# Will this change to a Trainium2 kernel pass its check?

The kernel runs 3 model parts in a row (pe, gru, lumina) on the 8 cores of one Trainium2 chip. It is written with Tile and Bass and kept as a source tree under src/, which a build step joins into one file. The check builds it, runs it in the instruction-level simulator with the race detector on, and compares the outputs with a reference. The source before the change passes.

## The change

~~~diff
--- a/src/pe/front.py
+++ b/src/pe/front.py
@@ -3,10 +3,10 @@
 from src.lumina import load as l_load
 from src.pe import attention, ln_a, load, proj, qkv
 from src.pe import config as c
-PE = """H12 T0 H3 T1 H2 B K0 T2 Q0 T3 V0 c0 c1 T4 c2 c3 T5 c4 c5 K1 k0 T6 Q1 q0 T7 V1 k1 T8 q1 T9 K2 k2
-        P0 V2 P1 V3 P2 Q2 P3 V4 q2 P4 h2 P5 h2"""
-ACT = "W T0 T1 B K0 D0 T2 Q0 D1 T3 V0 c0 c1 T4 c2 c3 T5 c4 c5 K1 T6 Q1 T7 V1 T8 T9 K2 V2 V3 Q2 V4"
-DVE = """S0 G0 S1 N0 G1 A W S2 N1 G2 S3 N2 G3 S4 N3 G4 S5 N4 G5 S6 N5 G6 S7 N6 G7 S8 N7 G8 S9 N8 G9 k0 q0 N9 k1 q1 k2
+PE = """H12 T0 H2 c0 c1 T1 c2 c3 c4 c5 B K0 T2 Q0 T3 V0 T4 T5 K1 k0 T6 Q1 q0 T7 V1 k1 T8 q1 T9 K2 k2
+        P0 Q2 P1 V2 P2 V3 q2 P3 V4 P4 h1 P5 h1"""
+ACT = "D0 D1 T0 T1 W c0 c1 T2 c2 c3 B K0 T3 c4 c5 Q0 V0 T4 T5 K1 T6 Q1 T7 V1 T8 T9 K2 Q2 V2 V3 V4"
+DVE = """S0 G0 S1 N0 G1 S2 N1 A W G2 S3 N2 G3 S4 N3 G4 S5 N4 G5 S6 N5 G6 S7 N6 G7 S8 N7 G8 S9 N8 G9 k0 q0 N9 k1 q1 k2
          M0 M1 M2 M3 q2 M4 M5"""
 UNIT = {"K": lambda g: 2 * g, "Q": lambda g: 2 * g + 1}
 def steps(order):
@@ -31,7 +31,7 @@
                 ln_a.biases(nc, a, t, s, stream, tk)
             elif op in "Hh":
                 s.vv.wait(nc.tensor, 5 if op == "h" else 0)
-                warm(nc, a, t, i, 6)
+                warm(nc, a, t, i, 6 if op == "h" else 1)
             elif op == "c":
                 qkv.table_block(nc, a, t, k, s, i)
             elif op == "P":
--- a/src/pe/ln_a.py
+++ b/src/pe/ln_a.py
@@ -10,11 +10,12 @@
     pe = nc.tensor
     for ticket in [tk["gb"][1]] + tk["w"] + [tk["bv"]]:
         stream.need(pe, ticket)
+    s.ht.wait(pe, 2)
     b_a = t["gb_a"][:, 1, :]
     for m in range(2):
         for ch in range(c.K):
-            pe.matmul(a.bank(7, 1, at=m), lhsT=t["wraw"][:, m, ch, :], rhs=b_a[:, ch : ch + 1], start=ch == 0, stop=ch == c.K - 1)
-    row = a.bank(7, 128, rows=slice(0, 1), at=64)
+            pe.matmul(a.bank(1, 1, at=m), lhsT=t["wraw"][:, m, ch, :], rhs=b_a[:, ch : ch + 1], start=ch == 0, stop=ch == c.K - 1)
+    row = a.bank(1, 128, rows=slice(0, 1), at=64)
     for ch in range(c.K):
         pe.matmul(row, lhsT=b_a[:, ch : ch + 1], rhs=t["wraw"][:, 2, ch, :], start=ch == 0, stop=False)
     s.bm.up(pe.matmul(row, lhsT=t["ones"][0:1, 0:1], rhs=t["bvraw"][:, :], start=False, stop=True))
@@ -23,8 +24,8 @@
         stream.need(nc.scalar, ticket)
     s.bm.wait(nc.scalar, 1)
     for m in range(2):
-        s.be.up(nc.scalar.activation(t["beff"][:, m : m + 1], a.bank(7, 1, at=m), AF.Identity, bias=t["bqk"][:, m : m + 1]))
-    s.be.up(nc.scalar.copy(t["bvrow"][:, :], a.bank(7, 128, rows=slice(0, 1), at=64)))
+        s.be.up(nc.scalar.activation(t["beff"][:, m : m + 1], a.bank(1, 1, at=m), AF.Identity, bias=t["bqk"][:, m : m + 1]))
+    s.be.up(nc.scalar.copy(t["bvrow"][:, :], a.bank(1, 128, rows=slice(0, 1), at=64)))
 def scale_weights(nc, t, s, stream, tk, eng, chunks):
     s.vec.wait(eng, 1)
     for ticket in tk["w"]:
@@ -53,6 +54,7 @@
 def transpose(nc, a, t, k, s, i):
     s.hr.wait(nc.tensor, i + 1)
     s.ht.wait(nc.tensor, i - 1)
+    s.be.wait(nc.tensor, 3 if i == 3 else 0)
     ps, h = a.bank_bf(i % 2), t[f"hrow{i % 3}"]
     for ch in range(c.K):
         last = nc.tensor.transpose(ps[:, 128 * ch : 128 * ch + 128], h[:, ch :: c.K], k.ident)
--- a/src/pe/qkv.py
+++ b/src/pe/qkv.py
@@ -22,18 +22,18 @@
 def table_block(nc, a, t, k, s, x):
     j, at, w, tile = block(x)
     s.cd.wait(nc.tensor, 2 * j + 2)
-    s.cs.wait(nc.tensor, x - 1)
     for n in range(w):
-        last = rope.transpose(nc, t["csdup"], j, tile + n, w, n, k.ident, a.bank(4 + x % 2, 128 * w))
+        last = rope.transpose(nc, t["csdup"], j, tile + n, w, n, k.ident, a.bank(2 + x, 128 * w))
     s.ct.up(last)
 def store_block(nc, a, t, s, x):
     j, at, w, _ = block(x)
     s.ct.wait(nc.scalar, x + 1)
-    s.cs.up(nc.scalar.copy(t[("cosT", "sinT")[j]][:, at : at + 128 * w], a.bank(4 + x % 2, 128 * w)))
+    s.cs.up(nc.scalar.copy(t[("cosT", "sinT")[j]][:, at : at + 128 * w], a.bank(2 + x, 128 * w)))
 def project(nc, a, t, s, m):
     col, at, n, _ = unit(m)
     s.ws.wait(nc.tensor, 8)
     s.ht.wait(nc.tensor, (at + n) // 128)
+    s.cs.wait(nc.tensor, m % 2 + 1)
     s.qb.wait(nc.tensor, m - 1)
     ps = a.bank(2 + m % 2, n)
     for ch in range(c.K):
@@ -66,6 +66,7 @@
     s.ws.wait(nc.tensor, 8)
     s.ht.wait(nc.tensor, 2 * v + 2)
     s.be.wait(nc.tensor, 3)
+    s.cs.wait(nc.tensor, v % 2 + 5)
     s.vv.wait(nc.tensor, v - 1)
     for i in range(2):
         ps = a.bank(6 + v % 2, 128, at=128 * i)
~~~

## Review

The diff rewrites the three order strings PE, ACT and DVE in src/pe/front.py and the operand of warm. Which op letter dispatches to which function on each engine, and what do the loops around the hunk at line 31 issue before and after these orders?

~~~text
$ cat -n src/pe/front.py | sed -n '1,80p'
1	from src.common.sems import sems
2	from src.common.warm import warm
3	from src.lumina import load as l_load
4	from src.pe import attention, ln_a, load, proj, qkv
5	from src.pe import config as c
6	PE = """H12 T0 H3 T1 H2 B K0 T2 Q0 T3 V0 c0 c1 T4 c2 c3 T5 c4 c5 K1 k0 T6 Q1 q0 T7 V1 k1 T8 q1 T9 K2 k2
7	        P0 V2 P1 V3 P2 Q2 P3 V4 q2 P4 h2 P5 h2"""
8	ACT = "W T0 T1 B K0 D0 T2 Q0 D1 T3 V0 c0 c1 T4 c2 c3 T5 c4 c5 K1 T6 Q1 T7 V1 T8 T9 K2 V2 V3 Q2 V4"
9	DVE = """S0 G0 S1 N0 G1 A W S2 N1 G2 S3 N2 G3 S4 N3 G4 S5 N4 G5 S6 N5 G6 S7 N6 G7 S8 N7 G8 S9 N8 G9 k0 q0 N9 k1 q1 k2
10	         M0 M1 M2 M3 q2 M4 M5"""
11	UNIT = {"K": lambda g: 2 * g, "Q": lambda g: 2 * g + 1}
12	def steps(order):
13	    for step in order.split():
14	        yield step[0], int(step[1:] or 0)
15	def section(tc, a, t, k, ins, stream):
16	    nc = tc.nc
17	    s = sems(tc, "pf", "vt vec bm be ws st ag ve rs hr tr ht cd ct cs pj qb rt t1 qc ro fr pv vv s mx nm nt st2 ex po ln rc nd pp wo fin")
18	    done = {}
19	    a.used.clear()
20	    with tc.tile_critical(name="pe_front", done=done):
21	        tk = load.first(nc, t, ins, stream)
22	        nc.scalar.preload_act_table_set("natural_log_exp_and_others")
23	        tk |= load.second(nc, t, ins, stream, tk)
24	        for i in range(c.TILES):
25	            ln_a.rstd(nc, t, k, s, i)
26	        qkv.frame(nc, t, s)
27	        for op, i in steps(PE):
28	            if op == "T":
29	                ln_a.transpose(nc, a, t, k, s, i)
30	            elif op == "B":
31	                ln_a.biases(nc, a, t, s, stream, tk)
32	            elif op in "Hh":
33	                s.vv.wait(nc.tensor, 5 if op == "h" else 0)
34	                warm(nc, a, t, i, 6)
35	            elif op == "c":
36	                qkv.table_block(nc, a, t, k, s, i)
37	            elif op == "P":
38	                attention.score_pair(nc, a, t, s, i)
39	            elif op == "V":
40	                qkv.values(nc, a, t, s, i)
41	            elif op in "KQ":
42	                qkv.project(nc, a, t, s, UNIT[op](i))
43	            else:
44	                qkv.rotate(nc, a, t, k, s, UNIT[op.upper()](i))
45	        for op, i in steps(ACT):
46	            if op == "D":
47	                qkv.duplicate(nc, t, s, stream, tk, i)
48	            elif op == "W":
49	                ln_a.scale_weights(nc, t, s, stream, tk, nc.scalar, range(3))
50	            elif op == "T":
51	                ln_a.evacuate(nc, a, t, s, i)
52	            elif op == "B":
53	                ln_a.store_biases(nc, a, t, s, stream, tk)
54	            elif op == "c":
55	                qkv.store_block(nc, a, t, s, i)
56	            elif op == "V":
57	                qkv.store_values(nc, a, t, s, i)
58	            else:
59	                qkv.add_bias(nc, a, t, s, UNIT[op](i))
60	        for op, i in steps(DVE):
61	            if op == "S":
62	                ln_a.stats(nc, t, s, stream, tk, i)
63	            elif op == "G":
64	                ln_a.aggregate(nc, t, s, i)
65	            elif op == "N":
66	                ln_a.normalize(nc, t, s, i)
67	            elif op == "M":
68	                attention.max_pair(nc, a, t, s, i)
69	            elif op == "A":
70	                ln_a.gain(nc, t, s, stream, tk)
71	            elif op == "W":
72	                ln_a.scale_weights(nc, t, s, stream, tk, nc.vector, range(3, 8))
73	            else:
74	                qkv.combine(nc, a, t, s, UNIT[op.upper()](i))
75	        attention.programs(nc, a, t, k, s)
76	        s.vv.wait(nc.sync, 5)
77	        s.ro.wait(nc.sync, 12)
78	        tk["w_down"] = load.down(nc, t, ins, stream, 1)
79	        tk |= l_load.modulation(nc, t, ins, stream)
80	        proj.fold_scale(nc, t, s, stream, tk)
~~~

front.py shows the dispatch: T is ln_a.transpose on PE and ln_a.evacuate on ACT, B is biases and store_biases, c is the table blocks, H and h are warm. The diff moves the biases to bank 1, which the transposes index by i % 2. Which waits and increments of ht, tr, bm and be in ln_a.py guard bank 1?

~~~text
$ cat -n src/pe/ln_a.py | sed -n '1,75p'
1	from concourse import mybir
2	from src.common import norm
3	from src.pe import config as c
4	AF = mybir.ActivationFunctionType
5	ALU = mybir.AluOpType
6	def gain(nc, t, s, stream, tk):
7	    stream.need(nc.vector, tk["gb"][0])
8	    s.vec.up(nc.vector.tensor_copy(t["gain"][:, :], t["gb_a"][:, 0, :]))
9	def biases(nc, a, t, s, stream, tk):
10	    pe = nc.tensor
11	    for ticket in [tk["gb"][1]] + tk["w"] + [tk["bv"]]:
12	        stream.need(pe, ticket)
13	    b_a = t["gb_a"][:, 1, :]
14	    for m in range(2):
15	        for ch in range(c.K):
16	            pe.matmul(a.bank(7, 1, at=m), lhsT=t["wraw"][:, m, ch, :], rhs=b_a[:, ch : ch + 1], start=ch == 0, stop=ch == c.K - 1)
17	    row = a.bank(7, 128, rows=slice(0, 1), at=64)
18	    for ch in range(c.K):
19	        pe.matmul(row, lhsT=b_a[:, ch : ch + 1], rhs=t["wraw"][:, 2, ch, :], start=ch == 0, stop=False)
20	    s.bm.up(pe.matmul(row, lhsT=t["ones"][0:1, 0:1], rhs=t["bvraw"][:, :], start=False, stop=True))
21	def store_biases(nc, a, t, s, stream, tk):
22	    for ticket in tk["bqk"]:
23	        stream.need(nc.scalar, ticket)
24	    s.bm.wait(nc.scalar, 1)
25	    for m in range(2):
26	        s.be.up(nc.scalar.activation(t["beff"][:, m : m + 1], a.bank(7, 1, at=m), AF.Identity, bias=t["bqk"][:, m : m + 1]))
27	    s.be.up(nc.scalar.copy(t["bvrow"][:, :], a.bank(7, 128, rows=slice(0, 1), at=64)))
28	def scale_weights(nc, t, s, stream, tk, eng, chunks):
29	    s.vec.wait(eng, 1)
30	    for ticket in tk["w"]:
31	        stream.need(eng, ticket)
32	    for ch in chunks:
33	        out, w, g = t["wqkv"][:, :, ch, :], t["wraw"][:, :, ch, :], t["gain"][:, ch : ch + 1]
34	        if eng is nc.scalar:
35	            s.ws.up(eng.activation(out, w, AF.Copy, scale=g))
36	        else:
37	            s.ws.up(eng.tensor_scalar(out, w, g, None, ALU.mult))
38	def stats(nc, t, s, stream, tk, i):
39	    stream.need(nc.vector, tk["x", i])
40	    raw = t["raw"][:, i % 2, :]
41	    for j in range(2):
42	        s.st.up(nc.vector.bn_stats(out=raw[:, 6 * j : 6 * j + 6], in_=t["x"][:, i, 512 * j : 512 * j + 512]))
43	def aggregate(nc, t, s, i):
44	    s.st.wait(nc.vector, 2 * i + 2)
45	    s.ag.up(nc.vector.bn_aggr(out=t["mv"][:, i, :], in_=t["raw"][:, i % 2, :]))
46	def rstd(nc, t, k, s, i):
47	    s.ag.wait(nc.gpsimd, i + 1)
48	    s.rs.up(norm.rstd(nc, t["mv"][:, i, 1:2], t["rs"][:, i : i + 1], k.mhalf[:, 0:1], c.EPS, s.ve))
49	def normalize(nc, t, s, i):
50	    s.rs.wait(nc.vector, i + 1)
51	    s.tr.wait(nc.vector, i - 2)
52	    s.hr.up(norm.normalize(nc, t[f"hrow{i % 3}"][:, :], t["x"][:, i, :], t["mv"][:, i, 0:1], t["rs"][:, i : i + 1]))
53	def transpose(nc, a, t, k, s, i):
54	    s.hr.wait(nc.tensor, i + 1)
55	    s.ht.wait(nc.tensor, i - 1)
56	    ps, h = a.bank_bf(i % 2), t[f"hrow{i % 3}"]
57	    for ch in range(c.K):
58	        last = nc.tensor.transpose(ps[:, 128 * ch : 128 * ch + 128], h[:, ch :: c.K], k.ident)
59	    s.tr.up(last)
60	def evacuate(nc, a, t, s, i):
61	    s.tr.wait(nc.scalar, i + 1)
62	    ps = a.bank_bf(i % 2).rearrange("p (c r) -> p c r", c=c.K)
63	    s.ht.up(nc.scalar.copy(t["hT"][:, :, 128 * i : 128 * i + 128], ps))
~~~

ln_a.py shows evacuate raising ht and store_biases raising be three times; the diff makes biases wait ht for 2 and transpose 3 wait be for 3. Still open are the table banks 2 to 7 against project, rotate, values and scores, and new queue orders. What do the qkv.py bodies wait on, and which banks do they use?

~~~text
$ cat -n src/pe/qkv.py | sed -n '1,80p'
1	from concourse import mybir
2	from src.common import rope
3	from src.pe import config as c
4	AF = mybir.ActivationFunctionType
5	ALU = mybir.AluOpType
6	def unit(m):
7	    at, n = c.GROUPS[m // 2]
8	    return (0 if m % 2 else 1), at, n, ("QA", "QB") if m % 2 else ("KA", "KB")
9	def frame(nc, t, s):
10	    s.rs.wait(nc.gpsimd, c.TILES)
11	    jobs = [(name, slice(half, half + 64), 0.0) for name, half in (("QA", 64), ("QB", 0), ("KA", 64), ("KB", 0))]
12	    for name, rows, value in jobs + [("KA", slice(64, 65), 1.0), ("KB", slice(0, 1), 1.0)]:
13	        s.fr.wait(nc.gpsimd, s.fr.n)
14	        s.fr.up(nc.gpsimd.memset(t[name][rows, :], value))
15	def duplicate(nc, t, s, stream, tk, j):
16	    for ticket in tk["cs"][3 * j : 3 * j + 3]:
17	        stream.need(nc.scalar, ticket)
18	    for h in range(2):
19	        s.cd.up(rope.duplicate(nc, t["csrow"], t["csdup"], c.TILES, j, h))
20	def block(x):
21	    return x // 3, *((0, 4, 0), (512, 4, 4), (1024, 2, 8))[x % 3]
22	def table_block(nc, a, t, k, s, x):
23	    j, at, w, tile = block(x)
24	    s.cd.wait(nc.tensor, 2 * j + 2)
25	    s.cs.wait(nc.tensor, x - 1)
26	    for n in range(w):
27	        last = rope.transpose(nc, t["csdup"], j, tile + n, w, n, k.ident, a.bank(4 + x % 2, 128 * w))
28	    s.ct.up(last)
29	def store_block(nc, a, t, s, x):
30	    j, at, w, _ = block(x)
31	    s.ct.wait(nc.scalar, x + 1)
32	    s.cs.up(nc.scalar.copy(t[("cosT", "sinT")[j]][:, at : at + 128 * w], a.bank(4 + x % 2, 128 * w)))
33	def project(nc, a, t, s, m):
34	    col, at, n, _ = unit(m)
35	    s.ws.wait(nc.tensor, 8)
36	    s.ht.wait(nc.tensor, (at + n) // 128)
37	    s.qb.wait(nc.tensor, m - 1)
38	    ps = a.bank(2 + m % 2, n)
39	    for ch in range(c.K):
40	        last = nc.tensor.matmul(ps, lhsT=t["wqkv"][:, col, ch, :], rhs=t["hT"][:, ch, at : at + n], start=ch == 0, stop=ch == c.K - 1)
41	    s.pj.up(last)
42	def add_bias(nc, a, t, s, m):
43	    col, at, n, _ = unit(m)
44	    s.be.wait(nc.scalar, 2)
45	    s.pj.wait(nc.scalar, m + 1)
46	    s.qb.up(nc.scalar.activation(t["qk0"][:, col, at : at + n], a.bank(2 + m % 2, n), AF.Identity, bias=t["beff"][:, col : col + 1]))
47	def rotate(nc, a, t, k, s, m):
48	    col, at, n, _ = unit(m)
49	    s.qb.wait(nc.tensor, m + 1)
50	    s.cs.wait(nc.tensor, 6)
51	    s.t1.wait(nc.tensor, m - 1)
52	    s.rt.up(nc.tensor.matmul(a.bank(4 + m % 2, n), lhsT=k.rot, rhs=t["qk0"][:, col, at : at + n], start=True, stop=True))
53	def combine(nc, a, t, s, m):
54	    col, at, n, names = unit(m)
55	    cols = slice(at, at + n)
56	    q, tmp = t["qk0"][:, col, cols], t["rope_tmp"][:, m % 2, 0:n]
57	    s.cs.wait(nc.vector, 6)
58	    s.rt.wait(nc.vector, m + 1)
59	    s.t1.up(nc.vector.tensor_tensor(out=tmp, in0=a.bank(4 + m % 2, n), in1=t["sinT"][:, cols], op=ALU.mult))
60	    s.qc.up(nc.vector.tensor_tensor(out=q, in0=q, in1=t["cosT"][:, cols], op=ALU.mult))
61	    s.qc.wait(nc.vector, m + 1)
62	    for h, name in enumerate(names):
63	        rows = slice(64 * h, 64 * h + 64)
64	        s.ro.up(nc.vector.tensor_tensor(out=t[name][rows, cols], in0=q[rows], in1=tmp[rows], op=ALU.add))
65	def values(nc, a, t, s, v):
66	    s.ws.wait(nc.tensor, 8)
67	    s.ht.wait(nc.tensor, 2 * v + 2)
68	    s.be.wait(nc.tensor, 3)
69	    s.vv.wait(nc.tensor, v - 1)
70	    for i in range(2):
71	        ps = a.bank(6 + v % 2, 128, at=128 * i)
72	        for ch in range(c.K):
73	            nc.tensor.matmul(ps, lhsT=t["hT"][:, ch, 128 * (2 * v + i) : 128 * (2 * v + i) + 128], rhs=t["wqkv"][:, 2, ch, :], start=ch == 0, stop=False)
74	        last = nc.tensor.matmul(ps, lhsT=t["ones"][0:1, :], rhs=t["bvrow"][:, :], start=False, stop=True)
75	    s.pv.up(last)
76	def store_values(nc, a, t, s, v):
77	    s.pv.wait(nc.scalar, v + 1)
78	    out = t["V"][:, 2 * v : 2 * v + 2, :].rearrange("p n (x d) -> p n x d", x=3)[:, :, 0::2, :]
79	    s.vv.up(nc.scalar.copy(out, a.bank(6 + v % 2, 256).rearrange("p (n x d) -> p n x d", n=2, x=2)))
~~~

qkv.py shows project on banks 2 and 3, rotate on 4 and 5 behind cs 6, values on 6 and 7, which answers the table banks against these three. The diff also moves Q2 ahead of P1 and values 2 and 3 later among the score pairs. Which banks and waits does score_pair use, and what does max_pair release?

~~~text
$ cat -n src/pe/attention.py | sed -n '1,80p'
1	from concourse import mybir
2	from src.common import attend
3	from src.pe import config as c
4	AF = mybir.ActivationFunctionType
5	BLOCKS = (512, 768, 1024, 0, 256)
6	Q, PER = 256, 5
7	CHUNKS = ((0, 512), (512, 512), (1024, 256))
8	SPREAD = ((1, 0), (1, 0), (1, 1), (1, 1), (0, 0))
9	AB = ("A", "B")
10	def head(h):
11	    return slice(64 * h, 64 * h + 64)
12	def tile(b, i):
13	    return BLOCKS[b] // 128 + i
14	def use(p):
15	    return 2 * p + p // 6
16	def score_pair(nc, a, t, s, p):
17	    b, i, (at, w) = p // 6, p % 6 // 3, CHUNKS[p % 3]
18	    u = use(p)
19	    s.mx.wait(nc.tensor, u - 1)
20	    s.ht.wait(nc.tensor, 10)
21	    s.qb.wait(nc.tensor, 5)
22	    s.ro.wait(nc.tensor, 12 if b else 10)
23	    q = slice(128 * tile(b, i), 128 * tile(b, i) + 128)
24	    for h, x in enumerate(AB):
25	        last = nc.tensor.matmul(a.bank((u + h) % 3, w), lhsT=t["Q" + x][head(h), q], rhs=t["K" + x][head(h), at : at + w], start=True, stop=True)
26	    s.s.up(last)
27	def max_pair(nc, a, t, s, p):
28	    s.s.wait(nc.vector, p + 1)
29	    i = p // 3
30	    for h in range(2):
31	        s.mx.up(attend.maxima(nc, a.bank((use(p) + h) % 3, CHUNKS[p % 3][1]), t["mx"][:, i % 2, h, p % 3 : p % 3 + 1]))
32	def negate(nc, t, s, i):
33	    s.mx.wait(nc.vector, use(3 * i + 2) + 2)
34	    s.nm.up(attend.negate(nc, t["mx"][:, i % 2, :, :], t["nmx"][:, tile(i // 2, i % 2), :]))
35	def turn_maxima(nc, a, t, k, s, b):
36	    u = use(6 * b + 5) + 2
37	    s.mx.wait(nc.tensor, u - 2)
38	    s.nm.wait(nc.tensor, 2 * b + 2)
39	    for i in range(2):
40	        for h in range(2):
41	            row = slice(64 - 64 * h, 65 - 64 * h)
42	            last = nc.tensor.transpose(a.bank_bf(u % 3, 128, rows=row, at=128 * i), t["nmx"][:, tile(b, i), h : h + 1], k.ident)
43	    s.nt.up(last)
44	def store_maxima(nc, a, t, s, b):
45	    u = use(6 * b + 5) + 2
46	    s.nt.wait(nc.vector, b + 1)
47	    s.fr.wait(nc.vector, 6)
48	    for h, x in enumerate(AB):
49	        row = slice(64 - 64 * h, 65 - 64 * h)
50	        last = nc.vector.tensor_copy(t["Q" + x][row, BLOCKS[b] : BLOCKS[b] + Q], a.bank_bf(u % 3, 256, rows=row))
51	    s.mx.up(last)
52	def scores(nc, a, t, s, n):
53	    b, pair = n // PER, 4 + 2 * (n % 2)
54	    s.mx.wait(nc.tensor, use(6 * b + 5) + 3)
55	    s.ex.wait(nc.tensor, n - 1)
56	    if n == 0:
57	        s.t1.wait(nc.tensor, 6)
58	        s.qb.wait(nc.tensor, 6)
59	        s.vv.wait(nc.tensor, 5)
60	        s.fr.wait(nc.tensor, 6)
61	    q = slice(BLOCKS[b], BLOCKS[b] + Q)
62	    for kt in range(2):
63	        j = 2 * (n % PER) + kt
64	        for h, x in enumerate(AB):
65	            last = nc.tensor.matmul(a.bank(pair + h, Q, at=Q * kt), lhsT=t["K" + x][:, 128 * j : 128 * j + 128], rhs=t["Q" + x][:, q], start=True, stop=True)
66	    s.st2.up(last)
67	def exponentials(nc, a, t, s, n):
68	    s.st2.wait(nc.scalar, n + 1)
69	    s.po.wait(nc.scalar, n - 2)
70	    s.ex.up(nc.scalar.activation(t["PT"][:, n % 3, :], a.bank(4 + 2 * (n % 2), 1024), AF.Exp, scale=c.SCALE))
71	def weigh(nc, a, t, s, n):
72	    b = n // PER
73	    s.ex.wait(nc.tensor, n + 1)
74	    if n % PER == 0:
75	        s.nd.wait(nc.tensor, 2 * b)
76	    for kt in range(2):
77	        j = 2 * (n % PER) + kt
78	        for h in range(2):
79	            last = nc.tensor.matmul(a.bank(3, Q, at=Q * h), lhsT=t["V"][:, j, 64 * h : 64 * h + 128], rhs=t["PT"][:, n % 3, 512 * h + Q * kt : 512 * h + Q * kt + Q],
80	                                    start=j == 0 and h == 0, stop=j == c.TILES - 1, skip_group_check=True)
~~~

attention.py shows score_pair on banks 0, 1 and 2 behind ht 10, qb 5 and mx, so Q2 in bank 3 does not meet it. Now ACT runs D0, D1 and the table copies earlier, D0 and D1 before the weight scaling and c0 to c3 before B. Where are csrow, csdup, cosT, sinT, wraw, bvraw and gb_a placed, and do any share bytes?

~~~text
$ grep -rnE 'csrow|csdup|cosT|sinT|wraw|bvraw|gb_a|"qk0"|rope_tmp|hrow' src
src/pe/plan.py:5:    "wraw": ("A", 40960, (128, 3, 8, 128), BF),
src/pe/plan.py:7:    "hrow0": ("A", 53248, (128, 1024), BF),
src/pe/plan.py:8:    "hrow1": ("A", 55296, (128, 1024), BF),
src/pe/plan.py:9:    "hrow2": ("D", 30720, (128, 1024), BF),
src/pe/plan.py:10:    "qk0": ("A", 57344, (128, 2, 1280), BF),
src/pe/plan.py:11:    "csrow": ("A", 62464, (128, 2, 10, 32), BF),
src/pe/plan.py:15:    "csdup": ("D", 19456, (128, 2, 10, 128), BF),
src/pe/plan.py:19:    "gb_a": ("D", 3424, (128, 2, 8), BF),
src/pe/plan.py:26:    "cosT": ("D", 4096, (128, 1280), BF),
src/pe/plan.py:27:    "sinT": ("D", 6656, (128, 1280), BF),
src/pe/plan.py:34:    "bvraw": ("D", 18432, (1, 128), BF),
src/pe/plan.py:35:    "rope_tmp": ("D", 32768, (128, 2, 512), BF),
src/pe/ln_a.py:8:    s.vec.up(nc.vector.tensor_copy(t["gain"][:, :], t["gb_a"][:, 0, :]))
src/pe/ln_a.py:13:    b_a = t["gb_a"][:, 1, :]
src/pe/ln_a.py:16:            pe.matmul(a.bank(7, 1, at=m), lhsT=t["wraw"][:, m, ch, :], rhs=b_a[:, ch : ch + 1], start=ch == 0, stop=ch == c.K - 1)
src/pe/ln_a.py:19:        pe.matmul(row, lhsT=b_a[:, ch : ch + 1], rhs=t["wraw"][:, 2, ch, :], start=ch == 0, stop=False)
src/pe/ln_a.py:20:    s.bm.up(pe.matmul(row, lhsT=t["ones"][0:1, 0:1], rhs=t["bvraw"][:, :], start=False, stop=True))
src/pe/ln_a.py:33:        out, w, g = t["wqkv"][:, :, ch, :], t["wraw"][:, :, ch, :], t["gain"][:, ch : ch + 1]
src/pe/ln_a.py:52:    s.hr.up(norm.normalize(nc, t[f"hrow{i % 3}"][:, :], t["x"][:, i, :], t["mv"][:, i, 0:1], t["rs"][:, i : i + 1]))
src/pe/ln_a.py:56:    ps, h = a.bank_bf(i % 2), t[f"hrow{i % 3}"]
src/pe/load.py:13:            k["w"] = [stream.load(sp, t["wraw"][:, m, :, :], ins[name].rearrange("(p j) n -> p j n", j=8)) for m, name in enumerate(("pe_w_q", "pe_w_k", "pe_w_v"))]
src/pe/load.py:14:    k["cs"] = [x for j, name in enumerate(("pe_cos", "pe_sin")) for x in rope.load(stream, act, ins[name], t["csrow"], j, ((0, 4), (512, 4), (1024, 2)))]
src/pe/load.py:16:    k["gb"] = [stream.load(pool, t["gb_a"][:, j, :], ins[name].rearrange("(p j) -> p j", j=8)) for j, name in enumerate(("pe_g_a", "pe_b_a"))]
src/pe/load.py:18:    k["bv"] = stream.load(pool, t["bvraw"][:, :], ins["pe_b_v"][:].partition_broadcast(1))
src/pe/qkv.py:19:        s.cd.up(rope.duplicate(nc, t["csrow"], t["csdup"], c.TILES, j, h))
src/pe/qkv.py:27:        last = rope.transpose(nc, t["csdup"], j, tile + n, w, n, k.ident, a.bank(4 + x % 2, 128 * w))
src/pe/qkv.py:32:    s.cs.up(nc.scalar.copy(t[("cosT", "sinT")[j]][:, at : at + 128 * w], a.bank(4 + x % 2, 128 * w)))
src/pe/qkv.py:46:    s.qb.up(nc.scalar.activation(t["qk0"][:, col, at : at + n], a.bank(2 + m % 2, n), AF.Identity, bias=t["beff"][:, col : col + 1]))
src/pe/qkv.py:52:    s.rt.up(nc.tensor.matmul(a.bank(4 + m % 2, n), lhsT=k.rot, rhs=t["qk0"][:, col, at : at + n], start=True, stop=True))
src/pe/qkv.py:56:    q, tmp = t["qk0"][:, col, cols], t["rope_tmp"][:, m % 2, 0:n]
src/pe/qkv.py:59:    s.t1.up(nc.vector.tensor_tensor(out=tmp, in0=a.bank(4 + m % 2, n), in1=t["sinT"][:, cols], op=ALU.mult))
src/pe/qkv.py:60:    s.qc.up(nc.vector.tensor_tensor(out=q, in0=q, in1=t["cosT"][:, cols], op=ALU.mult))
src/common/rope.py:3:def load(stream, queue, source, csrow, j, blocks):
src/common/rope.py:7:        tickets.append(stream.load(queue, csrow[:, j, tile : tile + w, :], src))
src/common/rope.py:10:def duplicate(nc, csrow, out, n, j, h):
src/common/rope.py:12:    return nc.scalar.copy(dst, csrow[:, j, :, :].unsqueeze(3).broadcast_to([128, n, 32, 2]))
src/lumina/plan.py:15:    "lwraw": ("D", 32768, (128, 12, 576), BF),
src/lumina/plan.py:26:    "lcsdup": ("B", 57344, (128, 2, 2, 128), BF),
src/lumina/fold.py:10:    raw, m0 = t["lwraw"], t["modb"]
src/lumina/fold.py:22:        nc.vector.tensor_scalar(out, t["lwraw"][:, q, :], s[:, 12 + q : 13 + q], None, ALU.mult)
(44 lines in all)
~~~

The plan offsets print csdup at D 19456, cosT at D 4096, sinT at D 6656, bvraw at D 18432 and csrow at A 62464; their neighbours did not all print. Which other tiles does src/pe/plan.py place around those bytes, and could earlier csdup, cosT or sinT writes meet one still being read?

~~~text
$ cat -n src/pe/plan.py | sed -n '1,60p'
1	from src.common.arena import BF, F32
2	PLAN = {
3	    "x": ("A", 0, (128, 10, 1024), BF),
4	    "hT": ("A", 20480, (128, 8, 1280), BF),
5	    "wraw": ("A", 40960, (128, 3, 8, 128), BF),
6	    "wqkv": ("A", 47104, (128, 3, 8, 128), BF),
7	    "hrow0": ("A", 53248, (128, 1024), BF),
8	    "hrow1": ("A", 55296, (128, 1024), BF),
9	    "hrow2": ("D", 30720, (128, 1024), BF),
10	    "qk0": ("A", 57344, (128, 2, 1280), BF),
11	    "csrow": ("A", 62464, (128, 2, 10, 32), BF),
12	    "w_down": ("A", 0, (128, 32, 1024), BF),
13	    "w_up": ("B", 0, (128, 8, 4096), BF),
14	    "w_o": ("C", 0, (128, 8, 1024), BF),
15	    "csdup": ("D", 19456, (128, 2, 10, 128), BF),
16	    "vec": ("D", 3136, (128, 48), F32),
17	    "gain": ("D", 3328, (128, 8), F32),
18	    "bqk": ("D", 3872, (128, 2), BF),
19	    "gb_a": ("D", 3424, (128, 2, 8), BF),
20	    "mv": ("D", 3456, (128, 16, 2), F32),
21	    "rs": ("D", 3584, (128, 16), F32),
22	    "beff": ("D", 3648, (128, 4), F32),
23	    "raw": ("D", 3680, (128, 2, 12), F32),
24	    "mx": ("D", 3776, (128, 2, 2, 3), F32),
25	    "tiny": ("D", 3840, (128, 4), F32),
26	    "cosT": ("D", 4096, (128, 1280), BF),
27	    "sinT": ("D", 6656, (128, 1280), BF),
28	    "QA": ("D", 9216, (128, 1280), BF),
29	    "QB": ("D", 11776, (128, 1280), BF),
30	    "KA": ("D", 28160, (128, 1280), BF),
31	    "KB": ("D", 61440, (128, 1280), BF),
32	    "V": ("D", 14336, (128, 10, 192), BF),
33	    "bvrow": ("D", 18176, (1, 128), BF),
34	    "bvraw": ("D", 18432, (1, 128), BF),
35	    "rope_tmp": ("D", 32768, (128, 2, 512), BF),
36	    "PT": ("D", 19456, (128, 3, 1024), BF),
37	    "nmx": ("D", 25600, (128, 10, 2), BF),
38	    "rc": ("D", 30720, (128, 2, 256), F32),
39	    "send_g": ("D", 34816, (128, 8, 96), BF),
40	    "send_e": ("D", 36352, (128, 8, 64), BF),
41	    "recv_g": ("D", 37376, (128, 8, 96), BF),
42	    "recv_e": ("D", 38912, (128, 8, 64), BF),
43	    "xo_g": ("D", 39936, (96, 1024), BF),
44	    "xo_e": ("D", 41984, (128, 512), BF),
45	    "bc_g": ("D", 43008, (128, 4, 1024), BF),
46	    "bc_e": ("D", 51200, (128, 4, 512), BF),
47	    "xb_g": ("D", 55296, (96, 1024), F32),
48	    "xb_e": ("D", 59392, (128, 512), F32),
49	    "h2T": ("D", 61440, (128, 8, 160), BF),
50	    "ones": ("D", 64000, (128, 128), BF),
51	    "vrow": ("D", 64256, (48, 128), BF),
52	    "hid": ("D", 4096, (128, 32, 160), BF),
53	    "bb_g": ("D", 19456, (96, 1024), F32),
54	    "bb_e": ("D", 23552, (128, 512), F32),
55	    "h2_g": ("D", 25600, (96, 1024), BF),
56	    "h2_e": ("D", 27648, (128, 512), BF),
57	    "y_g": ("D", 28672, (96, 1024), BF),
58	    "y_e": ("D", 30720, (128, 512), BF),
59	}
~~~

The grep pointed to src/pe/load.py lines 13 to 18, where tickets w, cs, gb and bv are made on several queues. ACT now takes D0 and D1 first, before T0, T1, W and B. Which loads stand before the cs tickets, on which queues, and does any wait on a later ACT or DVE step?

~~~text
$ cat -n src/pe/load.py | sed -n '1,60p'
1	from concourse import bass
2	from src.common import rope
3	from src.pe import config as c
4	VECS = (("pe_g_m", 0, 8), ("pe_b_m", 8, 8), ("pe_b_up", 16, 32))
5	BC = ("pe_ls_a", "pe_b_o", "pe_ls_m", "pe_b_down")
6	def first(nc, t, ins, stream):
7	    k = {}
8	    act, sp = nc.scalar, nc.sync
9	    x = ins["pe_x"].rearrange("(n p) d -> p n d", p=128)
10	    for i in range(c.TILES):
11	        k["x", i] = stream.load(sp, t["x"][:, i, :], x[:, i, :])
12	        if i == 1:
13	            k["w"] = [stream.load(sp, t["wraw"][:, m, :, :], ins[name].rearrange("(p j) n -> p j n", j=8)) for m, name in enumerate(("pe_w_q", "pe_w_k", "pe_w_v"))]
14	    k["cs"] = [x for j, name in enumerate(("pe_cos", "pe_sin")) for x in rope.load(stream, act, ins[name], t["csrow"], j, ((0, 4), (512, 4), (1024, 2)))]
15	    pool = nc.gpsimd
16	    k["gb"] = [stream.load(pool, t["gb_a"][:, j, :], ins[name].rearrange("(p j) -> p j", j=8)) for j, name in enumerate(("pe_g_a", "pe_b_a"))]
17	    k["bqk"] = [stream.load(pool, t["bqk"][:, j : j + 1], ins[name].rearrange("(p o) -> p o", o=1)) for j, name in enumerate(("pe_b_q", "pe_b_k"))]
18	    k["bv"] = stream.load(pool, t["bvraw"][:, :], ins["pe_b_v"][:].partition_broadcast(1))
19	    return k
20	def own_rows(nc, t, ins, pid):
21	    g = ins["pe_x"][c.FIRST :, :].rearrange("(t s) d -> t s d", t=c.STEPS)
22	    for s in range(c.STEPS):
23	        nc.sync.dma_start(out=t["xo_g"][16 * s : 16 * s + 16, :], in_=g[s, bass.ds(pid * 16, 16), :])
24	    for n in range(2):
25	        nc.sync.dma_start(out=t["xo_e"][64 * n : 64 * n + 64, :], in_=ins["pe_x"][bass.ds(pid * 64, 64), 512 * n : 512 * n + 512])
26	def second(nc, t, ins, stream, tk):
27	    k = {}
28	    for ticket in tk["w"] + tk["cs"] + tk["gb"] + tk["bqk"] + [tk["bv"]]:
29	        stream.need(nc.sync, ticket)
30	    k["vec"] = [stream.load(nc.sync, t["vrow"][row : row + n, :], ins[name].rearrange("(c p) -> c p", p=128)) for name, row, n in VECS]
31	    k["bc"] = [stream.load(nc.sync, t["bc_g"][:, j, :], ins[name][:].partition_broadcast(128)) for j, name in enumerate(BC)]
32	    k["bc_e"] = []
33	    for n in range(2):
34	        for ticket in k["bc"]:
35	            stream.need(nc.sync, ticket)
36	        k["bc_e"].append(stream.load(nc.sync, t["bc_e"][64 * n : 64 * n + 64, :, :], t["bc_g"][64 * n : 64 * n + 64, :, 512 * n : 512 * n + 512]))
37	    w_o, w_up = (ins[n].rearrange("(c p) n -> p c n", p=128) for n in ("pe_w_o", "pe_w_up"))
38	    k["w_o"] = [stream.load(nc.sync, t["w_o"][:, 4 * m : 4 * m + 4, :], w_o[:, 4 * m : 4 * m + 4, :]) for m in range(2)]
39	    k["w_up"] = [stream.load(nc.sync, t["w_up"][:, m, :], w_up[:, m, :]) for m in range(8)]
40	    return k
41	def down(nc, t, ins, stream, part):
42	    w = ins["pe_w_down"].rearrange("(c p) n -> p c n", p=128)
43	    return [stream.load(nc.sync, t["w_down"][:, 4 * m : 4 * m + 4, :], w[:, 4 * m : 4 * m + 4, :]) for m in range(4 * part, 4 * part + 4)]
~~~

load.py shows the cs loads on the ACT queue at line 14 of first, after which no later step is needed, and plan.py shows csdup sharing bytes with PT, bb_g and bb_e. The bank and bank_bf calls and a.used come from the arena. Does arena.py keep one view per bank, and what marks a bank as used or owned?

~~~text
$ cat -n src/common/arena.py | sed -n '1,60p'
1	from concourse import mybir
2	BF = mybir.dt.bfloat16
3	F32 = mybir.dt.float32
4	SIZE = {BF: 2, F32: 4}
5	REGIONS = {"A": (0, 65536), "B": (65536, 65536), "C": (131072, 16384), "D": (147456, 65344)}
6	TOTAL = 212800
7	BANK = 512
8	class Tensors(dict):
9	    def __init__(self, used):
10	        super().__init__()
11	        self.used = used
12	    def __getitem__(self, name):
13	        self.used.add(name)
14	        return super().__getitem__(name)
15	class Arena:
16	    def __init__(self, nc):
17	        self.nc = nc
18	        base = -(-nc.sbuf_base // 32) * 32
19	        self.slab = nc.alloc_sbuf_tensor("arena_slab", [128, TOTAL], mybir.dt.uint8)
20	        self.base = base
21	        self.pairs = [nc.alloc_psum_tensor(f"banks{2 * i}{2 * i + 1}", [128, 2 * BANK], F32) for i in range(4)]
22	        self.used = set()
23	        self.t = Tensors(self.used)
24	    def place(self, plan):
25	        for name, (region, offset, shape, dtype) in plan.items():
26	            start, room = REGIONS[region]
27	            size = SIZE[dtype]
28	            for n in shape[1:]:
29	                size *= n
30	            assert offset % 32 == 0 and offset + size <= room, (name, offset, size, room)
31	            assert name not in self.t, name
32	            self.t[name] = self.nc.alloc_sbuf_tensor_at(name, list(shape), dtype, offset=self.base + start + offset)
33	        return self.t
34	    def bank(self, i, cols=BANK, rows=slice(0, 128), at=0):
35	        start = BANK * (i % 2) + at
36	        assert start + cols <= 2 * BANK
37	        self.used.add(i // 2)
38	        return self.pairs[i // 2][rows, start : start + cols]
39	    def bank_bf(self, i, cols=2 * BANK, rows=slice(0, 128), at=0):
40	        return self.bank(i, cols // 2, rows, at // 2).bitcast(BF)
41	    def whole(self, *names):
42	        out = []
43	        for n in names:
44	            x = self.pairs[n] if isinstance(n, int) else dict.__getitem__(self.t, n)
45	            out.append(x[tuple(slice(None) for _ in x.shape)])
46	        return out
47	    def touched(self, *but):
48	        names = [n for n in self.used if n not in but]
49	        return self.whole(*sorted(names, key=str))
~~~

arena.py shows fixed PSUM pairs sliced at 512 float32 columns per bank, with used collecting tensor names and pair numbers, so bank 1 is one range for transposes and biases. K0 now waits cs for 1, V0 for 5 and K1 for 1 again. How does sems treat a wait that is lower than an earlier one, or not above zero?

~~~text
$ cat -n src/common/sems.py | sed -n '1,60p'
1	class Sem:
2	    def __init__(self, tc, name):
3	        self.sem = tc.alloc_semaphore(name)
4	        self.n = 0
5	        self.seen = {}
6	    def up(self, inst, by=1):
7	        inst.then_inc(self.sem, by)
8	        self.n += by
9	        return self.n
10	    def wait(self, engine, value):
11	        key = str(engine.engine)
12	        if value > self.seen.get(key, 0):
13	            engine.wait_ge(self.sem, value)
14	            self.seen[key] = value
15	def sems(tc, prefix, names):
16	    space = type("Sems", (), {})()
17	    for name in names.split():
18	        setattr(space, name, Sem(tc, f"{prefix}_{name}"))
19	    return space
~~~

The diff sends the H warm-up to bank 1 instead of 6 and, by the hunk, keeps bank 6 for h behind vv 5. What does warm in src/common/warm.py, imported at front.py line 2, read and write in that bank?

~~~text
$ cat -n src/common/warm.py | sed -n '1,40p'
1	def warm(nc, a, t, n, bank=7, times=4):
2	    ones = t["ones"][:, :].unsqueeze(1).broadcast_to([128, times, 128])
3	    for _ in range(n):
4	        last = nc.tensor.matmul(a.bank(bank, 128 * times).rearrange("p (n c) -> p n c", n=times), lhsT=t["ones"][:, :], rhs=ones, start=True, stop=True)
5	    return last
~~~

sems.py skips a wait at or below the value already awaited by that engine, and warm.py only writes its bank from PE with ones. H12 now writes bank 1 at the section start. What runs before pe front.section, and does anything there touch a PSUM bank or write ones?

~~~text
$ grep -rnE 'section\(|front\.|Arena\(|"ones"|\.place\(|tile_critical|warm\(|k\.ident\b|def bank|barrier' src
src/pe/front.py:15:def section(tc, a, t, k, ins, stream):
src/pe/front.py:20:    with tc.tile_critical(name="pe_front", done=done):
src/pe/front.py:34:                warm(nc, a, t, i, 6)
src/pe/plan.py:50:    "ones": ("D", 64000, (128, 128), BF),
src/pe/ln_m.py:11:    s.vt.up(nc.tensor.transpose(a.bank_bf(3, 48, at=64), t["vrow"][:, :], k.ident[0:48, 0:48]))
src/pe/ln_m.py:53:            last = nc.tensor.transpose(ps, h[:, 128 * ch : 128 * ch + 128], k.ident[0:96, 0:96])
src/pe/ln_m.py:60:            last = nc.tensor.transpose(a.bank_bf(3 - j // 2, 128, at=128 * (j % 2)), h[:, 128 * j : 128 * j + 128], k.ident)
src/pe/ln_a.py:20:    s.bm.up(pe.matmul(row, lhsT=t["ones"][0:1, 0:1], rhs=t["bvraw"][:, :], start=False, stop=True))
src/pe/ln_a.py:58:        last = nc.tensor.transpose(ps[:, 128 * ch : 128 * ch + 128], h[:, ch :: c.K], k.ident)
src/pe/attention.py:42:            last = nc.tensor.transpose(a.bank_bf(u % 3, 128, rows=row, at=128 * i), t["nmx"][:, tile(b, i), h : h + 1], k.ident)
src/pe/back.py:4:def section(tc, a, t, k, ins, stream, tk):
src/pe/back.py:9:    with tc.tile_critical(name="pe_back", done=done):
src/pe/qkv.py:27:        last = rope.transpose(nc, t["csdup"], j, tile + n, w, n, k.ident, a.bank(4 + x % 2, 128 * w))
src/pe/qkv.py:74:        last = nc.tensor.matmul(ps, lhsT=t["ones"][0:1, :], rhs=t["bvrow"][:, :], start=False, stop=True)
src/gru/drive.py:6:        nc.tensor.transpose(ps[:, 128 * q : 128 * q + 96], y[:, 128 * q : 128 * q + 128], k.ident[0:96, 0:96])
src/gru/drive.py:16:        nc.tensor.transpose(ps[:, 96 * j : 96 * j + 96], t["ghb"][:, 128 * j : 128 * j + 128], k.ident[0:96, 0:96])
src/gru/recur.py:14:        nc.tensor.matmul(rz, lhsT=t["ones"][0:1, 0:32], rhs=b_rz, start=True, stop=False)
src/gru/recur.py:15:        nc.tensor.matmul(nx, lhsT=t["ones"][0:1, 0:32], rhs=b_n, start=True, stop=False)
src/schedule.py:24:    a = Arena(nc)
src/schedule.py:26:    t = a.place(PE_PLAN)
src/schedule.py:27:    a.place(LUMINA_EARLY)
src/schedule.py:28:    nc.vector.memset(t["ones"][:, :], 1.0)
src/schedule.py:32:    tk = front.section(tc, a, t, k, ins, stream)
src/schedule.py:33:    tc.no_sync_barrier()
src/schedule.py:37:    back.section(tc, a, t, k, ins, stream, tk)
src/schedule.py:44:    a.place(GRU_PLAN)
src/schedule.py:58:    a.place(LUMINA_PLAN)
src/common/warm.py:1:def warm(nc, a, t, n, bank=7, times=4):
src/common/warm.py:2:    ones = t["ones"][:, :].unsqueeze(1).broadcast_to([128, times, 128])
src/common/warm.py:4:        last = nc.tensor.matmul(a.bank(bank, 128 * times).rearrange("p (n c) -> p n c", n=times), lhsT=t["ones"][:, :], rhs=ones, start=True, stop=True)
src/common/arena.py:34:    def bank(self, i, cols=BANK, rows=slice(0, 128), at=0):
src/common/arena.py:39:    def bank_bf(self, i, cols=2 * BANK, rows=slice(0, 128), at=0):
src/common/consts.py:17:        t = arena.place(PLAN)
src/lumina/mod.py:10:    s.ct.up(pe.transpose(a.bank_bf(2, 12), t["lvrow"][:, :], k.ident[0:12, 0:12]))
src/lumina/fold.py:7:    nc.tensor.transpose(ps[:, 0:3], t["lgrow"][:, :], k.ident[0:3, 0:3])
src/lumina/ln.py:20:        nc.tensor.transpose(ps[:, 64 * j : 64 * j + 64], t["lh2"][0:64, 128 * j : 128 * j + 128], k.ident[0:64, 0:64])
src/lumina/ln.py:27:        nc.tensor.transpose(ps[:, 128 * j : 128 * j + 128], t["lh2"][:, 128 * j : 128 * j + 128], k.ident)
src/lumina/attention.py:14:        nc.tensor.transpose(ps[0:65, 0:128], t["lnmx"][:, u, 0:2, :].rearrange("p a b -> p (a b)")[:, 0:65], k.ident)
src/lumina/attention.py:15:        nc.tensor.transpose(ps[0:1, 128:256], t["lnmx"][:, u, 2, 0:1], k.ident)
src/lumina/attention.py:20:            scores(nc, a.bank(3, 256, at=256 * u), keys, u, q, t["ones"][p : p + 1, :], t["lnmT"][p : p + 1, slot, :])
(41 lines in all)
~~~

schedule.py lines 24 to 32 show front.section after placing and a memset of ones, and no earlier line there names a bank. The remaining question is the stream tickets: ACT now needs cs before w, and PE needs w later. How do load and need count their semaphores, and can the moved order meet another load's increment?

~~~text
$ grep -rnE 'class Stream|def (load|need|__init__)|then_inc|wait_ge|alloc_semaphore|self\.(lanes|seen|n|sems|count|ring|next|last|known|slots|used|tickets)\b|LANES|DEPTH|% |return .*ticket' src/common
src/common/arena.py:9:    def __init__(self, used):
src/common/arena.py:11:        self.used = used
src/common/arena.py:13:        self.used.add(name)
src/common/arena.py:16:    def __init__(self, nc):
src/common/arena.py:22:        self.used = set()
src/common/arena.py:23:        self.t = Tensors(self.used)
src/common/arena.py:30:            assert offset % 32 == 0 and offset + size <= room, (name, offset, size, room)
src/common/arena.py:35:        start = BANK * (i % 2) + at
src/common/arena.py:37:        self.used.add(i // 2)
src/common/arena.py:48:        names = [n for n in self.used if n not in but]
src/common/stream.py:1:DEPTH = 12
src/common/stream.py:2:class Stream:
src/common/stream.py:3:    def __init__(self, tc):
src/common/stream.py:6:        self.seen = {}
src/common/stream.py:7:    def load(self, queue, out, in_):
src/common/stream.py:10:            self.rings[key] = [0, [self.tc.alloc_semaphore(f"load_{key.split('.')[-1]}_{i}") for i in range(DEPTH)]]
src/common/stream.py:12:        turn, sem = ring[0] // DEPTH, ring[1][ring[0] % DEPTH]
src/common/stream.py:14:            queue.wait_ge(sem, 16 * turn)
src/common/stream.py:15:        queue.dma_start(out=out, in_=in_).then_inc(sem, 16)
src/common/stream.py:18:    def need(self, engine, ticket):
src/common/stream.py:21:        if value > self.seen.get(key, 0):
src/common/stream.py:22:            engine.wait_ge(sem, value)
src/common/stream.py:23:            self.seen[key] = value
src/common/consts.py:15:    def __init__(self, tc, arena):
src/common/rope.py:3:def load(stream, queue, source, csrow, j, blocks):
src/common/rope.py:9:    return tickets
src/common/sems.py:2:    def __init__(self, tc, name):
src/common/sems.py:3:        self.sem = tc.alloc_semaphore(name)
src/common/sems.py:4:        self.n = 0
src/common/sems.py:5:        self.seen = {}
src/common/sems.py:7:        inst.then_inc(self.sem, by)
src/common/sems.py:8:        self.n += by
src/common/sems.py:9:        return self.n
src/common/sems.py:12:        if value > self.seen.get(key, 0):
src/common/sems.py:13:            engine.wait_ge(self.sem, value)
src/common/sems.py:14:            self.seen[key] = value
~~~

stream.py lines 1 to 23 show rings of DEPTH 12 per queue, with need waiting only for a ticket's value and a reuse wait before a lane's next load, so a later need is not starved; whether the detector minds the later need was not shown in full. Does the changed kernel pass the check?

## Verdict

1. The change moves the biases and H warm-up to bank 1, gives the six table blocks banks 2 to 7, drops their cs wait, and reorders PE, ACT and DVE.
2. Bank 1: biases wait ht 2, after the T1 copy (ln_a.py:63). T3 is the next writer and waits be 3, raised by store_biases (lines 26-27). H writes it on PE before T1.
3. Banks 2 to 7: block x uses bank 2+x. Project waits cs 1 or 2, rotate cs 6 (qkv.py:50), values cs 5 or 6. These match the ACT copy order c0 to c5. The lower cs wait of K1 is skipped by sems.py:12 because PE has already waited higher.
4. The score pairs use banks 0 to 2 (attention.py:25) behind ht 10 and qb 5; Q2 uses bank 3 behind qb 4.
5. Queue order: T2 on PE follows K0, which needs ws 8, and ACT runs W before T2. ACT B precedes T3, so be 3 arrives. V0 needs cs 5, and ACT c4 follows T3, which PE issues before V0. P3 follows q2 on PE, and DVE M3 precedes q2; M2 already gives mx 6 where P3 needs 5.
6. Bytes: csdup shares with PT, which is written after scores; cosT and sinT share with hid, likely written much later.
7. The heaviest risk, a cycle around T3 and be, does not form. Open: later needs of w while sync reuses its ring (stream.py:12-15), weighed as likely harmless.

Forecast: passes.

## The check

~~~text
tile_stack_pe_gru_lumina.py: 40 modules, 1531 lines
Relative error of output 0 in the simulator: 3.135e-03
Relative error of output 1 in the simulator: 4.352e-03
Relative error of output 2 in the simulator: 4.836e-03
1 passed
~~~

## What the pass rests on

The check answered that the changed kernel passes, all three outputs within tolerance. The wait in transpose for be 3 at i equal to 3 is the one guard read between the ACT copies of the biases from bank 1 and the T3 transposes into it. Does the kernel fail once that wait alone is taken away?

The wait of PE for be 3 before T3 keeps the transposes of tile 3 out of bank 1 until ACT has read the bias sums there in store_biases. Without it PE reaches T3 after Q0 with waits for hr 4, ht 2 and cs 2, none of which follows step B on ACT; c2, c3 and B stand after T2 there. PE writes to bank 1 would then be unordered with the ACT reads for beff and bvrow, so the race detector should report a data race.

~~~diff
--- a/src/pe/ln_a.py
+++ b/src/pe/ln_a.py
@@ -54,7 +54,6 @@
 def transpose(nc, a, t, k, s, i):
     s.hr.wait(nc.tensor, i + 1)
     s.ht.wait(nc.tensor, i - 1)
-    s.be.wait(nc.tensor, 3 if i == 3 else 0)
     ps, h = a.bank_bf(i % 2), t[f"hrow{i % 3}"]
     for ch in range(c.K):
         last = nc.tensor.transpose(ps[:, 128 * ch : 128 * ch + 128], h[:, ch :: c.K], k.ident)
~~~

The run stops with a PsumBankConflict on the PSUM tensor banks01, between a PE transpose at ln_a.py in T3 and an ACT read in store_biases.

~~~text
tile_stack_pe_gru_lumina.py: 40 modules, 1530 lines
E   concourse.bass_interp.WorkerRaceCondition: Worker process crashed during simulation: 1 (exit code 1), 2 (exit code 1), 3 (exit code 1), 4 (exit code 1), 5 (exit code 1), 6 (exit code 1), 7 (exit code 1), 8 (exit code 1)
E   Worker 1 raised bass_rust.PsumBankConflict: PSUM bank conflict (core 0): Activation READ(banks01) and the earlier PE WRITE(banks01) both use PSUM bank 1, partitions 0-31, and nothing orders them: the earlier instruction is PE instruction #107 and engine Activation is only synchronized with PE instructions through #91. Two engines may not access one 2048-byte PSUM bank within the same 32-partition quadrant at the same time, reads included and whether or not their bytes overlap (here partitions 0-127 on PE and 0-127 on Activation): the bank is one single-ported RAM per partition and the hardware does not arbitrate. On trn2 the NEFF runs to completion and NRT reports TRAINIUM_NC_ERROR_TYPE_PSUM_COLLISION (NRT_EXEC_COMPLETED_WITH_ERR, code 1004), a colliding read can return corrupted data and a colliding Activation or DVE write is mostly dropped; measured for every pairing of a PE write, an Activation read or write and a DVE read or write in one block, clean across quadrants and across banks. Order the two with a semaphore wait, or put them on different banks. (neuron-cc's scheduler 
E   Prior Instruction I-430 :  PE Matmult out=[dt.bfloat16@banks01_set+1920:[[2048, 128], [1, 128]]] in=[dt.bfloat16@timed_kernel/cst_96_set:[[640, 128], [1, 128]], dt.bfloat16@timed_kernel/hrow0_112_set+7:[[1024, 128], [8, 128]]] start_tensor_calc=True stop_tensor_calc=True is_transpose=True tile_size=(128, 128) tile_position=(0, 0)  update:S[pf_tr]++1 layer=timed_kernel
E   Current Instruction I-690 : ACT Activation wait:S[pf_bm]>=1 out=[dt.float32@timed_kernel/beff_127_set:[[4, 128], [1, 1]]] in=[dt.float32@banks01_set+512:[[1024, 128], [1, 1]], dt.bfloat16@timed_kernel/bqk_123_set:[[2, 128], [1, 1]], 1, 0] func=ActivationFunctionType.Identity  update:S[pf_be]++1 layer=timed_kernel
E   Prior WRITE AP: PhysicalAccessPattern(ap=[[2048, 128], [1, 128]], offset=1920, dtype=dt.bfloat16, dynamic_ap_info=None, memref='banks01', memsetref='banks01_set', shape_register=None, bass_ap=None)
E   Current READ AP: PhysicalAccessPattern(ap=[[1024, 128], [1, 1]], offset=512, dtype=dt.float32, dynamic_ap_info=None, memref='banks01', memsetref='banks01_set', shape_register=None, bass_ap=None)
E   Prior Instruction Traceback:
E     File "test_sim_stack_pe_gru_lumina.py", line 1161, in test_tile_stack_pe_gru_lumina
E       _rtest()
E     File "test_sim_stack_pe_gru_lumina.py", line 867, in test_tile_stack_pe_gru_lumina
E       _ret = tile_stack_pe_gru_lumina_kernel(tc, ins, outs)
E     File "src/main.py:8, in tile_stack_pe_gru_lumina_kernel
E       schedule__run(tc, ins, outs)
E     File "src/schedule.py:32, in schedule__run
E       tk = pe_front__section(tc, a, t, k, ins, stream)
E     File "src/pe/front.py:29, in pe_front__section
E       pe_ln_a__transpose(nc, a, t, k, s, i)
E     File "src/pe/ln_a.py:59, in pe_ln_a__transpose
E       last = nc.tensor.transpose(ps[:, 128 * ch : 128 * ch + 128], h[:, ch :: pe_config__K], k.ident)
E   Current Instruction Traceback:
E     File "test_sim_stack_pe_gru_lumina.py", line 1161, in test_tile_stack_pe_gru_lumina
E       _rtest()
E     File "test_sim_stack_pe_gru_lumina.py", line 867, in test_tile_stack_pe_gru_lumina
E       _ret = tile_stack_pe_gru_lumina_kernel(tc, ins, outs)
E     File "src/main.py:8, in tile_stack_pe_gru_lumina_kernel
E       schedule__run(tc, ins, outs)
E     File "src/schedule.py:32, in schedule__run
E       tk = pe_front__section(tc, a, t, k, ins, stream)
E     File "src/pe/front.py:53, in pe_front__section
E       pe_ln_a__store_biases(nc, a, t, s, stream, tk)
E     File "src/pe/ln_a.py:27, in pe_ln_a__store_biases
E       s.be.up(nc.scalar.activation(t["beff"][:, m : m + 1], a.bank(1, 1, at=m), pe_ln_a__AF.Identity, bias=t["bqk"][:, m : m + 1]))
E   (The other workers' errors are in this exception's `raised`, and on stderr.)
1 failed
~~~

## Why

In src/pe/ln_a.py, biases writes its sums to bank 1 after PE waits ht 2, raised by the ACT copy of T1. At T3, the next PE step that writes this bank, transpose waits be 3, which store_biases reaches with its last read of bank 1. The kernel passed with this wait; taking it away alone made the run fail with PsumBankConflict, with nothing ordering the PE transpose of hrow0 into bank 1 and the ACT read for beff. The runs do not isolate the ht wait or the cs waits in src/pe/qkv.py.

In these runs, the kernel passed where the next PE write to the bank of the bias sums came after a PE wait for be 3, and failed where that wait was removed.

Read before the verdict: src/pe/front.py:1-80, src/pe/ln_a.py:1-75, src/pe/qkv.py:1-80, src/pe/attention.py:1-80, src/pe/plan.py:1-60, src/pe/load.py:1-60, src/common/arena.py:1-60, src/common/sems.py:1-60, src/common/warm.py:1-40.
